# Will this change to a Trainium2 kernel pass its check?

The kernel runs 3 model parts in a row (bitnet, griffin, tinyllama) on the 8 cores of one Trainium2 chip. It is written with Tile and Bass and kept as a source tree under src/, which a build step joins into one file. The check builds it, runs it in the instruction-level simulator with the race detector on, and compares the outputs with a reference. The source before the change passes.

## The change

~~~diff
--- a/src/bitnet/load.py
+++ b/src/bitnet/load.py
@@ -1,5 +1,5 @@
 from concourse import bass
-from src.bitnet.config import CHUNKS, FF_BLOCKS, FF_OWN, HALF_T, KV_OWN, T
+from src.bitnet.config import FF_BLOCKS, FF_OWN, HALF_T, KV_OWN, T
 from src.common.dims import CORES, P, blocks
 def chunks(w, cols):
     return w[:, cols].rearrange("(k p) n -> p k n", p=P)
@@ -7,60 +7,54 @@
     return bass.ds(k.core(k.nc.sync).id * 256, 256)
 def extra(k):
     return bass.ds(k.core(k.nc.sync).quad * P + 2048, P)
-def inputs(k):
-    x = k.ins["bitnet_x"]
+def x_rows(b):
+    a, m = blocks(T)[b]
+    return lambda k, t: [(t[:], k.ins["bitnet_x"][a : a + m, :])]
+def rope(k, t):
+    pieces = []
+    for i, name in enumerate(("bitnet_cos", "bitnet_sin")):
+        pieces += [(t[:, i, :2, :], k.ins[name][:256].rearrange("(b p) n -> p b n", p=P)), (t[:64, i, 2, :], k.ins[name][256:T])]
+    return pieces
+def x_extra(k, t):
+    rows = bass.ds(k.core(k.nc.sync).half * HALF_T, HALF_T)
+    return [(t[:], k.ins["bitnet_x"][rows, extra(k)].rearrange("(b p) n -> p b n", p=80))]
+def square(name, cols):
+    return lambda k, t: [(t[:], chunks(k.ins[name], cols(k)))]
+def up(part):
+    def pieces(k, t):
+        out = []
+        for i, name in enumerate(("bitnet_w_gate", "bitnet_w_up")):
+            w = k.ins[name]
+            rows = w[:2048].rearrange("(r j p) n -> j p r n", j=2, p=P)[part] if part < 2 else chunks(w[2048:], slice(0, FF_OWN))
+            out.append((t[:, :, i * FF_OWN : (i + 1) * FF_OWN], rows))
+        return out
+    return pieces
+def down(cols, tail):
+    def pieces(k, t):
+        w = k.ins["bitnet_w_down"].rearrange("(r f) n -> r f n", f=FF_OWN)
+        if tail:
+            return [(t[:], w[:, FF_BLOCKS * P :, :].rearrange("r p n -> p r n")[:, :, cols(k)])]
+        body = w[:, : FF_BLOCKS * P, :].rearrange("r (j p) n -> p r j n", p=P)
+        return [(t[:, r], body[:, r, :, cols(k)]) for r in range(CORES)]
+    return pieces
+LOADS = {
+    "b_x0": x_rows(0), "b_x1": x_rows(1), "b_x2r": x_rows(2), "b_rope": rope,
+    "b_wkv": lambda k, t: [(t[:, :, s], chunks(k.ins[f"bitnet_w_{n}"], slice(0, KV_OWN))) for s, n in enumerate("kv")],
+    "b_wq": square("bitnet_w_q", own), "b_wqx": square("bitnet_w_q", extra),
+    "b_xown": lambda k, t: [(t[:], k.ins["bitnet_x"][:256, own(k)].rearrange("(b p) n -> p b n", p=P))],
+    "b_xownb": lambda k, t: [(t[:], k.ins["bitnet_x"][256:T, own(k)])], "b_xext": x_extra,
+    "b_wo": square("bitnet_w_o", own), "b_wox": square("bitnet_w_o", extra),
+    "b_wgu0": up(0), "b_wgu1": up(1), "b_wgu2": up(2),
+    "b_wd": down(own, False), "b_wdt": down(own, True), "b_wdx": down(extra, False), "b_wdtx": down(extra, True),
+}
+def gains_in(k):
     k.cols.add("b_ga", k.ins["bitnet_g_a"].rearrange("(k p) -> k p", p=P))
     k.cols.load("rows0", k.nc.scalar)
-    for b, (a, m) in enumerate(blocks(T)):
-        t = k.ar.sb(("b_x0", "b_x1", "b_x2r")[b])
-        k.stream.load(t, [(t[:], x[a : a + m, :])])
-    rope = k.ar.sb("b_rope")
-    pieces = []
-    for i, name in enumerate(("bitnet_cos", "bitnet_sin")):
-        pieces += [(rope[:, i, :2, :], k.ins[name][:256].rearrange("(b p) n -> p b n", p=P)), (rope[:64, i, 2, :], k.ins[name][256:T])]
-    k.stream.load(rope, pieces, "small")
-def residual(k):
-    ar, core, x = k.ar, k.core(k.nc.sync), k.ins["bitnet_x"]
-    a, b, e = ar.sb("b_xown"), ar.sb("b_xownb"), ar.sb("b_xext")
-    k.stream.load(a, [(a[:], x[:256, own(k)].rearrange("(b p) n -> p b n", p=P))])
-    k.stream.load(b, [(b[:], x[256:T, own(k)])])
-    rows = x[bass.ds(core.half * HALF_T, HALF_T), extra(k)]
-    k.stream.load(e, [(e[:], rows.rearrange("(b p) n -> p b n", p=80))])
 def gains(k):
-    gm = k.ins["bitnet_g_m"].rearrange("(k p) -> k p", p=P)
-    k.cols.add("b_gm", gm[bass.ds(k.core(k.nc.sync).id * 2, 2), :])
-    k.cols.add("b_gm", gm[bass.ds(k.core(k.nc.sync).quad + 16, 1), :])
+    gm, core = k.ins["bitnet_g_m"].rearrange("(k p) -> k p", p=P), k.core(k.nc.sync)
+    k.cols.add("b_gm", gm[bass.ds(core.id * 2, 2), :])
+    k.cols.add("b_gm", gm[bass.ds(core.quad + 16, 1), :])
     k.cols.load("rows1", k.nc.sync)
-def kv(k):
-    t = k.ar.sb("b_wkv")
-    k.stream.load(t, [(t[:, :, s], chunks(k.ins[f"bitnet_w_{n}"], slice(0, KV_OWN))) for s, n in enumerate("kv")])
-def queries(k):
-    w = k.ins["bitnet_w_q"]
-    for name, cols in (("b_wq", own(k)), ("b_wqx", extra(k))):
-        k.stream.load(k.ar.sb(name), [(k.ar.sb(name)[:], chunks(w, cols))])
-def out(k):
-    k.stream.load(k.ar.sb("b_wo"), [(k.ar.sb("b_wo")[:], chunks(k.ins["bitnet_w_o"], own(k)))])
-def out_extra(k, after):
-    k.stream.load(k.ar.sb("b_wox"), [(k.ar.sb("b_wox")[:], chunks(k.ins["bitnet_w_o"], extra(k)))], after=after)
-def up(k, part, after=None):
-    t = k.ar.sb(f"b_wgu{part}")
-    pieces = []
-    for i, name in enumerate(("bitnet_w_gate", "bitnet_w_up")):
-        w = k.ins[name]
-        rows = w[:2048].rearrange("(r j p) n -> j p r n", j=2, p=P)[part] if part < 2 else chunks(w[2048:], slice(0, FF_OWN))
-        pieces.append((t[:, :, i * FF_OWN : (i + 1) * FF_OWN], rows))
-    k.stream.load(t, pieces, after=after)
-def down_part(k, name, last, cols, after):
-    w = k.ins["bitnet_w_down"].rearrange("(r f) n -> r f n", f=FF_OWN)
-    body = w[:, : FF_BLOCKS * P, :].rearrange("r (j p) n -> p r j n", p=P)
-    tail = w[:, FF_BLOCKS * P :, :].rearrange("r p n -> p r n")
-    t, u = k.ar.sb(name), k.ar.sb(last)
-    k.stream.load(t, [(t[:, r], body[:, r, :, cols]) for r in range(CORES)], after=after)
-    k.stream.load(u, [(u[:], tail[:, :, cols])], after=after)
-def down(k, after=None):
-    down_part(k, "b_wd", "b_wdt", own(k), after)
-def down_extra(k, after=None):
-    down_part(k, "b_wdx", "b_wdtx", extra(k), after)
 def clear(k):
     nc, ar = k.nc, k.ar
     nc.gpsimd.memset(ar.sb("b_rope")[64:, :, 2, :], 0.0)
--- a/src/common/kit.py
+++ b/src/common/kit.py
@@ -11,11 +11,11 @@
         self.quad = self.id % 4
         self.half = self.id // 4
 class Kit:
-    def __init__(self, tc, stack, ins, outs, arena):
+    def __init__(self, tc, stack, ins, outs, arena, loads):
         self.tc, self.nc, self.ins, self.outs, self.ar = tc, tc.nc, ins, outs, arena
         self.f32, self.cores = F32, {}
         self.ex = Exchange(tc, stack, arena)
-        self.stream = Stream(tc)
+        self.stream = Stream(self, loads)
         self.cols = Columns(tc.nc, arena)
         self.marks = {}
         self.sinks = [RowSink(self, f"rows{i}", out.shape) for i, out in enumerate(outs[:2])]
--- a/src/common/stream.py
+++ b/src/common/stream.py
@@ -10,21 +10,25 @@
     step, n = max(1, ROWS // (rows // out.shape[1])), out.shape[1]
     return [(out[:, a : min(a + step, n)], in_[:, a : min(a + step, n)]) for a in range(0, n, step)]
 class Stream:
-    def __init__(self, tc):
-        self.tc = tc
-        self.sems = {q: [tc.alloc_semaphore(f"{q}{i}", fresh=True) for i in range(n)] for q, n in RING.items()}
+    def __init__(self, k, loads):
+        self.k, self.loads, self.fine = k, loads, False
+        self.sems = {q: [k.tc.alloc_semaphore(f"{q}{i}", fresh=True) for i in range(n)] for q, n in RING.items()}
         self.turn = dict.fromkeys(RING, 0)
-        self.fine = False
-    def load(self, tile, pieces, queue="big", after=None):
-        nc = self.tc.nc
-        engine = nc.sync if queue == "big" else nc.scalar
+    def run(self, *items, after=None, queue="big"):
+        for item in items:
+            self._load(item, after, queue)
+            after = None
+    def _load(self, item, after, queue):
+        tc, tile = self.k.tc, self.k.ar.sb(item)
+        pieces = self.loads[item](self.k, tile)
+        if self.fine:
+            pieces = [piece for pair in pieces for piece in cut(*pair)]
+        engine = tc.nc.sync if queue == "big" else tc.nc.scalar
         sem = self.sems[queue][self.turn[queue] % RING[queue]]
         self.turn[queue] += 1
-        if self.fine:
-            pieces = [piece for pair in pieces for piece in cut(*pair)]
-        with self.tc.tile_critical(done={(sem, 16 * len(pieces)): [tile[:]]}) as section:
+        with tc.tile_critical(done={(sem, 16 * len(pieces)): [tile[:]]}) as section:
             for out, in_ in pieces:
                 engine.dma_start(out=out, in_=in_).then_inc(sem, 16)
         if after is not None:
-            wait_for(self.tc, section, after, "the exchange goes first")
+            wait_for(tc, section, self.k.marks[after], "the exchange goes first")
 
--- a/src/griffin/load.py
+++ b/src/griffin/load.py
@@ -1,10 +1,10 @@
 from src.common.dims import P
 from src.griffin.config import TAPS
 COLUMNS = ("g_a", "b_y", "b_u", "rate", "b_r", "b_i", "b_o", "g_m")
-def weight(k, t, name, after=None):
-    w = k.ins["griffin_" + name].rearrange("(k p) n -> p k n", p=P)
-    t = k.ar.sb(t)
-    k.stream.load(t, [(t[:], w)], after=after)
+WEIGHTS = {"wu": "u", "wy": "y", "wr": "r", "wi": "i", "wo": "o", "wg": "mgate", "wm": "mup", "wd": "mdown"}
+def weight(name):
+    return lambda k, t: [(t[:], k.ins[name].rearrange("(k p) n -> p k n", p=P))]
+LOADS = {f"g_{item}": weight(f"griffin_w_{name}") for item, name in WEIGHTS.items()}
 def columns(k):
     for name in COLUMNS:
         k.cols.add("g_" + name, k.ins["griffin_" + name].rearrange("(j p) -> j p", p=P))
--- a/src/main.py
+++ b/src/main.py
@@ -1,4 +1,5 @@
 from contextlib import ExitStack
+from src.bitnet.load import LOADS as b_loads
 from src.bitnet.plan import BANKS as b_banks
 from src.bitnet.plan import ITEMS as BITNET
 from src.common import consts
@@ -7,9 +8,11 @@
 from src.common.exchange import ITEMS as EXCHANGE
 from src.common.kit import Kit
 from src.common.stages import LAST
+from src.griffin.load import LOADS as g_loads
 from src.griffin.plan import BANKS as g_banks
 from src.griffin.plan import ITEMS as GRIFFIN
 from src.schedule import run
+from src.tinyllama.load import LOADS as t_loads
 from src.tinyllama.plan import BANKS as t_banks
 from src.tinyllama.plan import ITEMS as TINYLLAMA
 EIGHT = ("core_a", "core_b", "hbm")
@@ -27,5 +30,5 @@
 def tile_stack_bitnet_griffin_tinyllama_kernel(tc, ins, outs):
     with ExitStack() as stack:
         arena = Arena(tc, stack, consts.items(LAST) + EXCHANGE + BITNET + GRIFFIN + TINYLLAMA, {**WARM, **b_banks, **g_banks, **t_banks})
-        run(Kit(tc, stack, ins, outs, arena))
+        run(Kit(tc, stack, ins, outs, arena, {**b_loads, **g_loads, **t_loads}))
 
--- a/src/schedule.py
+++ b/src/schedule.py
@@ -14,20 +14,20 @@
 from src.tinyllama import out as t_out
 from src.tinyllama import qkv as t_qkv
 def start(k):
-    nc = k.nc
+    nc, stream = k.nc, k.stream
     for engine in (nc.vector, nc.scalar):
         k.read_index(engine)
     nc.scalar.preload_act_table(ACT.Exp)
     consts.make(nc, k.ar)
     load.clear(k)
-    load.inputs(k)
+    load.gains_in(k)
+    stream.run("b_x0", "b_x1", "b_x2r")
+    stream.run("b_rope", queue="small")
     k.read_index(nc.sync, nc.gpsimd)
     consts.warm(nc, k.ar, "warm7", 30)
-    load.kv(k)
-    load.queries(k)
-    load.residual(k)
+    stream.run("b_wkv", "b_wq", "b_wqx", "b_xown", "b_xownb", "b_xext")
     load.gains(k)
-    load.out(k)
+    stream.run("b_wo")
     attend.masks(k)
 def later_columns(k):
     g_load.columns(k)
@@ -46,9 +46,7 @@
     norm_in.turn_x(k)
     norm_in.stats(k)
     qkv.kv(k)
-    load.out_extra(k, k.marks["kv"])
-    for part in range(2):
-        load.up(k, part)
+    k.stream.run("b_wox", "b_wgu0", "b_wgu1", after="kv")
     norm_in.rope_tables(k)
     weave = Weave()
     weave.add(qkv.queries(k, 0) + qkv.queries(k, 1))
@@ -61,40 +59,33 @@
     k.cols.turn("rows1", "b_s")
     attend.run(k, weave)
     k.stream.fine = True
-    load.up(k, 2, k.marks["mix"])
+    k.stream.run("b_wgu2", after="mix")
     consts.warm(k.nc, k.ar, "warm7", 8)
     out.run(k)
-    load.down(k, k.marks["x2"])
-    load.down_extra(k)
-    for t, name in (("g_wu", "w_u"), ("g_wy", "w_y")):
-        g_load.weight(k, t, name)
+    k.stream.run("b_wd", "b_wdt", "b_wdx", "b_wdtx", "g_wu", "g_wy", after="x2")
     later_columns(k)
     up.pack_tails(k)
     consts.warm(k.nc, k.ar, "warm4", 6)
     up.run(k)
-    for t, name in (("g_wr", "w_r"), ("g_wi", "w_i"), ("g_wo", "w_o")):
-        g_load.weight(k, t, name, k.marks["hid"])
+    k.stream.run("g_wr", "g_wi", "g_wo", after="hid")
     k.cols.turn("rows", "g_stat")
     tables_of_all(k)
     down.run(k, enter.ready)
-    g_load.weight(k, "g_wg", "w_mgate", k.marks["y0"])
+    k.stream.run("g_wg", after="y0")
     k.nc.scalar.preload_act_table(ACT.Gelu_apprx_tanh)
 def griffin(k):
     for h in range(2):
         proj.run(k, h)
     k.nc.scalar.preload_act_table(ACT.Exp)
-    t_load.cache(k, "t_k", "tinyllama_k_past", k.marks["u"])
-    g_load.weight(k, "g_wm", "w_mup")
+    k.stream.run("t_k", "g_wm", after="u")
     for h in range(2):
         gates.run(k, h)
-    g_load.weight(k, "g_wd", "w_mdown", k.marks["g"])
+    k.stream.run("g_wd", after="g")
     for h in range(2):
         cache.turn_keys(k, range(4 * h, 4 * h + 4))
         g_out.run(k, h)
     cache.turn_keys(k, range(8, 12))
-    t_load.cache(k, "t_v", "tinyllama_v_past", k.marks["x2b"])
-    for t, name in (("t_wk1", "k"), ("t_wv", "v"), ("t_wq", "q")):
-        t_load.weight(k, t, name)
+    k.stream.run("t_v", "t_wk1", "t_wv", "t_wq", after="x2b")
     down.rows(k)
     down.send(k)
     for h in range(2):
@@ -103,7 +94,7 @@
     g_down.run(k, 0, lambda k, j: None)
     g_down.rows(k, 0)
     g_down.run(k, 1, t_enter.ready)
-    t_load.weight(k, "t_wo", "o", k.marks["y1"])
+    k.stream.run("t_wo", after="y1")
     k.nc.scalar.preload_act_table(ACT.Exp)
 def tinyllama(k):
     t_enter.mine(k)
--- a/src/tinyllama/load.py
+++ b/src/tinyllama/load.py
@@ -1,15 +1,20 @@
 from src.common.dims import P
 from src.tinyllama.config import E, SC
-def weight(k, t, name, after=None):
-    t = k.ar.sb(t)
-    k.stream.load(t, [(t[:], k.ins["tinyllama_w_" + name].rearrange("(k p) n -> p k n", p=P))], after=after)
+def weight(name):
+    return lambda k, t: [(t[:], k.ins["tinyllama_w_" + name].rearrange("(k p) n -> p k n", p=P))]
+def cache(name):
+    def pieces(k, t):
+        past = k.ins[f"tinyllama_{name}_past"]
+        assert tuple(past.shape) == (24, 1, 640, 64), past.shape
+        return [(t[:], past[:, 0].rearrange("b (p c) e -> p b (c e)", c=SC))]
+    return pieces
+LOADS = {
+    "t_wq": weight("q"), "t_wk1": weight("k"), "t_wv": weight("v"), "t_wo": weight("o"),
+    "t_k": cache("k"), "t_v": cache("v"),
+}
 def double_keys(k):
     for h in range(2):
         k.nc.gpsimd.tensor_copy(k.ar.sb("t_wk")[:, :, h * E : h * E + E], k.ar.sb("t_wk1")[:])
-def cache(k, t, name, after=None):
-    past, t = k.ins[name], k.ar.sb(t)
-    assert tuple(past.shape) == (24, 1, 640, 64), past.shape
-    k.stream.load(t, [(t[:], past[:, 0].rearrange("b (p c) e -> p b (c e)", c=SC))], after=after)
 def columns(k):
     k.cols.add("t_g_a", k.ins["tinyllama_g_a"].rearrange("(j p) -> j p", p=P))
     for name in ("cos", "sin"):
~~~

## Review

The change moves the stream's loads into tables and gives only the first item of a group its wait. This asks what wait_for does, how the ring of semaphores is chosen, and how pieces are cut in the old stream.

~~~text
$ cat -n src/common/stream.py | sed -n '1,40p'
1	from src.common.order import wait_for
2	RING = {"big": 6, "small": 12}
3	ROWS = 512
4	def cut(out, in_):
5	    rows = 1
6	    for d in out.shape[:-1]:
7	        rows *= d
8	    if rows <= ROWS or len(out.shape) < 3:
9	        return [(out, in_)]
10	    step, n = max(1, ROWS // (rows // out.shape[1])), out.shape[1]
11	    return [(out[:, a : min(a + step, n)], in_[:, a : min(a + step, n)]) for a in range(0, n, step)]
12	class Stream:
13	    def __init__(self, tc):
14	        self.tc = tc
15	        self.sems = {q: [tc.alloc_semaphore(f"{q}{i}", fresh=True) for i in range(n)] for q, n in RING.items()}
16	        self.turn = dict.fromkeys(RING, 0)
17	        self.fine = False
18	    def load(self, tile, pieces, queue="big", after=None):
19	        nc = self.tc.nc
20	        engine = nc.sync if queue == "big" else nc.scalar
21	        sem = self.sems[queue][self.turn[queue] % RING[queue]]
22	        self.turn[queue] += 1
23	        if self.fine:
24	            pieces = [piece for pair in pieces for piece in cut(*pair)]
25	        with self.tc.tile_critical(done={(sem, 16 * len(pieces)): [tile[:]]}) as section:
26	            for out, in_ in pieces:
27	                engine.dma_start(out=out, in_=in_).then_inc(sem, 16)
28	        if after is not None:
29	            wait_for(self.tc, section, after, "the exchange goes first")
~~~

The diff rewrites the load calls in schedule.py. This asks in which order the old file issues loads, marks and compute stages, so that each grouped load can be placed.

~~~text
$ cat -n src/schedule.py | sed -n '1,80p'
1	from src.bitnet import attend, down, load, norm_in, out, qkv, up
2	from src.common import consts
3	from src.common.dims import ACT
4	from src.common.weave import Weave
5	from src.griffin import down as g_down
6	from src.griffin import enter, gates, proj, rates
7	from src.griffin import load as g_load
8	from src.griffin import out as g_out
9	from src.griffin import up as g_up
10	from src.tinyllama import attend as t_attend
11	from src.tinyllama import cache, tables
12	from src.tinyllama import enter as t_enter
13	from src.tinyllama import load as t_load
14	from src.tinyllama import out as t_out
15	from src.tinyllama import qkv as t_qkv
16	def start(k):
17	    nc = k.nc
18	    for engine in (nc.vector, nc.scalar):
19	        k.read_index(engine)
20	    nc.scalar.preload_act_table(ACT.Exp)
21	    consts.make(nc, k.ar)
22	    load.clear(k)
23	    load.inputs(k)
24	    k.read_index(nc.sync, nc.gpsimd)
25	    consts.warm(nc, k.ar, "warm7", 30)
26	    load.kv(k)
27	    load.queries(k)
28	    load.residual(k)
29	    load.gains(k)
30	    load.out(k)
31	    attend.masks(k)
32	def later_columns(k):
33	    g_load.columns(k)
34	    t_load.columns(k)
35	    k.cols.load("rows", k.nc.gpsimd)
36	def tables_of_all(k):
37	    rates.columns(k)
38	    proj.zero_pad(k)
39	    proj.tap_matrices(k)
40	    tables.rotation(k)
41	    tables.masks(k)
42	    tables.zero_queries(k)
43	def bitnet(k):
44	    start(k)
45	    k.cols.turn("rows0", "warm7")
46	    norm_in.turn_x(k)
47	    norm_in.stats(k)
48	    qkv.kv(k)
49	    load.out_extra(k, k.marks["kv"])
50	    for part in range(2):
51	        load.up(k, part)
52	    norm_in.rope_tables(k)
53	    weave = Weave()
54	    weave.add(qkv.queries(k, 0) + qkv.queries(k, 1))
55	    weave.rest()
56	    norm_in.residual(k)
57	    weave.add(qkv.queries(k, 2))
58	    qkv.pick(k)
59	    weave.fill(2)
60	    qkv.turn_keys(k)
61	    k.cols.turn("rows1", "b_s")
62	    attend.run(k, weave)
63	    k.stream.fine = True
64	    load.up(k, 2, k.marks["mix"])
65	    consts.warm(k.nc, k.ar, "warm7", 8)
66	    out.run(k)
67	    load.down(k, k.marks["x2"])
68	    load.down_extra(k)
69	    for t, name in (("g_wu", "w_u"), ("g_wy", "w_y")):
70	        g_load.weight(k, t, name)
71	    later_columns(k)
72	    up.pack_tails(k)
73	    consts.warm(k.nc, k.ar, "warm4", 6)
74	    up.run(k)
75	    for t, name in (("g_wr", "w_r"), ("g_wi", "w_i"), ("g_wo", "w_o")):
76	        g_load.weight(k, t, name, k.marks["hid"])
77	    k.cols.turn("rows", "g_stat")
78	    tables_of_all(k)
79	    down.run(k, enter.ready)
80	    g_load.weight(k, "g_wg", "w_mgate", k.marks["y0"])
~~~

The old loads took a mark by value and the new ones look it up by name. This asks where marks are written and where wait_for, tile_critical and stream.load occur in src/.

~~~text
$ grep -rnE 'marks|wait_for|tile_critical|stream\.|def sb' src
src/griffin/gates.py:37:        k.marks["g"] = k.ex.gather(k.ex.view("ex_a", OWN)[:, :, slot(h)], mine)
src/griffin/proj.py:57:    k.marks["u"] = k.ex.gather(k.ex.view("ex_b", OWN, 4096)[:, :, slot(h)], mine)
src/griffin/enter.py:15:    k.marks["y0"] = k.ex.gather(k.ex.view("ex_b", OWN)[:, :, at], ar.sb("g_xg")[:, at])
src/griffin/up.py:31:        k.marks["hid"] = k.ex.gather(landing(k, h)[:, :, at], hid[:, at])
src/griffin/load.py:7:    k.stream.load(t, [(t[:], w)], after=after)
src/griffin/out.py:16:            k.marks["x2b"] = k.ex.gather(k.ex.view("ex_b", OWN)[:, :, slot(h)], mine)
src/schedule.py:49:    load.out_extra(k, k.marks["kv"])
src/schedule.py:63:    k.stream.fine = True
src/schedule.py:64:    load.up(k, 2, k.marks["mix"])
src/schedule.py:67:    load.down(k, k.marks["x2"])
src/schedule.py:76:        g_load.weight(k, t, name, k.marks["hid"])
src/schedule.py:80:    g_load.weight(k, "g_wg", "w_mgate", k.marks["y0"])
src/schedule.py:86:    t_load.cache(k, "t_k", "tinyllama_k_past", k.marks["u"])
src/schedule.py:90:    g_load.weight(k, "g_wd", "w_mdown", k.marks["g"])
src/schedule.py:95:    t_load.cache(k, "t_v", "tinyllama_v_past", k.marks["x2b"])
src/schedule.py:106:    t_load.weight(k, "t_wo", "o", k.marks["y1"])
src/common/kit.py:20:        self.marks = {}
src/common/arena.py:45:    def sb(self, name):
src/common/stream.py:1:from src.common.order import wait_for
src/common/stream.py:25:        with self.tc.tile_critical(done={(sem, 16 * len(pieces)): [tile[:]]}) as section:
src/common/stream.py:29:            wait_for(self.tc, section, after, "the exchange goes first")
src/common/order.py:4:def wait_for(tc, later, earlier, reason):
src/common/exchange.py:3:from src.common.order import wait_for
src/common/exchange.py:25:            wait_for(self.tc, self.cc.last_trigger, after, "the landing bytes are free")
src/tinyllama/enter.py:12:        k.marks["y1"] = k.ex.gather(k.ex.view("ex_b", 2 * B), ar.sb("t_xg")[:].rearrange("p j b -> p (j b)"))
src/tinyllama/load.py:5:    k.stream.load(t, [(t[:], k.ins["tinyllama_w_" + name].rearrange("(k p) n -> p k n", p=P))], after=after)
src/tinyllama/load.py:12:    k.stream.load(t, [(t[:], past[:, 0].rearrange("b (p c) e -> p b (c e)", c=SC))], after=after)
src/bitnet/up.py:49:    k.marks["hid"] = k.ex.gather(k.ex.view("ex_t", T, rows=FF_TAIL), ar.sb("b_hidt")[:])
src/bitnet/attend.py:74:            k.marks["mix"] = k.ex.gather(k.ex.view("ex_a", OWN)[:, :, PARTS[j]], k.ar.sb("b_mix")[:, PARTS[j]])
src/bitnet/load.py:16:        k.stream.load(t, [(t[:], x[a : a + m, :])])
src/bitnet/load.py:21:    k.stream.load(rope, pieces, "small")
src/bitnet/load.py:25:    k.stream.load(a, [(a[:], x[:256, own(k)].rearrange("(b p) n -> p b n", p=P))])
src/bitnet/load.py:26:    k.stream.load(b, [(b[:], x[256:T, own(k)])])
src/bitnet/load.py:28:    k.stream.load(e, [(e[:], rows.rearrange("(b p) n -> p b n", p=80))])
src/bitnet/load.py:36:    k.stream.load(t, [(t[:, :, s], chunks(k.ins[f"bitnet_w_{n}"], slice(0, KV_OWN))) for s, n in enumerate("kv")])
src/bitnet/load.py:40:        k.stream.load(k.ar.sb(name), [(k.ar.sb(name)[:], chunks(w, cols))])
src/bitnet/load.py:42:    k.stream.load(k.ar.sb("b_wo"), [(k.ar.sb("b_wo")[:], chunks(k.ins["bitnet_w_o"], own(k)))])
src/bitnet/load.py:44:    k.stream.load(k.ar.sb("b_wox"), [(k.ar.sb("b_wox")[:], chunks(k.ins["bitnet_w_o"], extra(k)))], after=after)
src/bitnet/load.py:52:    k.stream.load(t, pieces, after=after)
src/bitnet/load.py:58:    k.stream.load(t, [(t[:, r], body[:, r, :, cols]) for r in range(CORES)], after=after)
(43 lines in all)
~~~

Kit line 20 sets marks before any load, so the name lookup has its dictionary. This asks how the arena places tiles and whether the order in which sb is called decides anything.

~~~text
$ cat -n src/common/arena.py | sed -n '1,80p'
1	from dataclasses import dataclass
2	from src.common.dims import row_bytes
3	SBUF_BYTES = 190 * 1024
4	BANK_BYTES = 2048
5	BANKS = 8
6	ALIGN = 64
7	@dataclass(frozen=True)
8	class Item:
9	    name: str
10	    shape: tuple
11	    dtype: object
12	    first: int
13	    last: int
14	    copies: int = 1
15	    def one(self):
16	        return -(-row_bytes(self.shape, self.dtype) // ALIGN) * ALIGN
17	    def bytes(self):
18	        return self.one() * self.copies
19	def pack(items):
20	    placed, offsets = [], {}
21	    for it in sorted(items, key=lambda i: (-i.bytes(), i.first, i.name)):
22	        live = sorted((o, o + n) for o, n, a, b in placed if a <= it.last and it.first <= b)
23	        at = 0
24	        for lo, hi in live:
25	            if lo - at >= it.bytes():
26	                break
27	            at = max(at, hi)
28	        assert at + it.bytes() <= SBUF_BYTES, f"arena: no room for {it.name} at {at}, {it.bytes()} bytes"
29	        assert it.name not in offsets, f"arena: {it.name} is listed twice"
30	        offsets[it.name] = at
31	        placed.append((at, it.bytes(), it.first, it.last))
32	    return offsets
33	class Arena:
34	    def __init__(self, tc, stack, items, banks):
35	        self.items = {it.name: it for it in items}
36	        self.offsets = pack(items)
37	        self.pool = stack.enter_context(tc.sbuf_pool(name="arena", bufs=1))
38	        self.banks = stack.enter_context(tc.psum_pool(name="banks", bufs=1))
39	        self.plan = banks
40	        self.tiles, self.turn, self.made = {}, {}, 0
41	    def _tile(self, it, copy):
42	        self.made += 1
43	        tag = f"{it.name}_{self.made}"
44	        return self.pool.tile(list(it.shape), it.dtype, name=tag, tag=tag, offset=self.offsets[it.name] + copy * it.one())
45	    def sb(self, name):
46	        if name not in self.tiles:
47	            self.tiles[name] = self._tile(self.items[name], 0)
48	        return self.tiles[name]
49	    def next(self, name):
50	        it = self.items[name]
51	        n = self.turn.get(name, 0)
52	        self.turn[name] = n + 1
53	        return self._tile(it, n % it.copies)
54	    def bank(self, name, i, shape, dtype):
55	        k = self.plan[name][i % len(self.plan[name])]
56	        assert k * BANK_BYTES + row_bytes(shape, dtype) <= BANKS * BANK_BYTES, shape
57	        self.made += 1
58	        tag = f"bank{k}_{self.made}"
59	        return self.banks.tile(list(shape), dtype, name=tag, tag=tag, offset=k * BANK_BYTES)
~~~

Stream line 29 passes the section, the mark and a reason to wait_for. This asks what kind of edge wait_for adds.

~~~text
$ cat -n src/common/order.py | sed -n '1,30p'
1	from concourse import mybir
2	def _inst(x):
3	    return x if isinstance(x, mybir.Instruction) else x.ins
4	def wait_for(tc, later, earlier, reason):
5	    info = mybir.DependencyInfo(mybir.DependencyClass.Sync, mybir.DependencyReason.DATA)
6	    tc.add_manual_dep(_inst(later), _inst(earlier).name, info, reason=reason)
~~~

Lines 80 to 106 of schedule.py hold the rest of the griffin and tinyllama loads named by the grep. This asks for their order around the marks u, g, x2b and y1.

~~~text
$ cat -n src/schedule.py | sed -n '80,130p'
80	    g_load.weight(k, "g_wg", "w_mgate", k.marks["y0"])
81	    k.nc.scalar.preload_act_table(ACT.Gelu_apprx_tanh)
82	def griffin(k):
83	    for h in range(2):
84	        proj.run(k, h)
85	    k.nc.scalar.preload_act_table(ACT.Exp)
86	    t_load.cache(k, "t_k", "tinyllama_k_past", k.marks["u"])
87	    g_load.weight(k, "g_wm", "w_mup")
88	    for h in range(2):
89	        gates.run(k, h)
90	    g_load.weight(k, "g_wd", "w_mdown", k.marks["g"])
91	    for h in range(2):
92	        cache.turn_keys(k, range(4 * h, 4 * h + 4))
93	        g_out.run(k, h)
94	    cache.turn_keys(k, range(8, 12))
95	    t_load.cache(k, "t_v", "tinyllama_v_past", k.marks["x2b"])
96	    for t, name in (("t_wk1", "k"), ("t_wv", "v"), ("t_wq", "q")):
97	        t_load.weight(k, t, name)
98	    down.rows(k)
99	    down.send(k)
100	    for h in range(2):
101	        g_up.run(k, h)
102	    t_load.double_keys(k)
103	    g_down.run(k, 0, lambda k, j: None)
104	    g_down.rows(k, 0)
105	    g_down.run(k, 1, t_enter.ready)
106	    t_load.weight(k, "t_wo", "o", k.marks["y1"])
107	    k.nc.scalar.preload_act_table(ACT.Exp)
108	def tinyllama(k):
109	    t_enter.mine(k)
110	    g_down.rows(k, 1)
111	    g_down.send(k)
112	    t_enter.rstd(k)
113	    t_qkv.queries(k)
114	    t_qkv.keys(k)
115	    t_qkv.values(k)
116	    for sink, out in zip(k.sinks, k.outs):
117	        sink.store(out)
118	    t_attend.run(k)
119	    t_out.send_mix(k)
120	    t_out.project(k)
121	    t_out.finish(k)
122	def run(k):
123	    with k.tc.manual_schedule():
124	        bitnet(k)
125	        griffin(k)
126	        tinyllama(k)
~~~

Wait_for adds one manual Sync edge, and schedule.py line 123 puts all stages under manual_schedule. The load order in the diff matches the old one. The change evaluates own(k) or extra(k) once for each of the pieces of down. This asks where partition_id and the scalar expressions of an index are defined in the libraries, and whether each use takes a register.

~~~text
$ grep -rnE 'def partition_id|class ScalarValue|def __floordiv__|def __mod__|def ds\(|def tile_critical' lib/concourse
(library or docs, not printed)
~~~

Down now builds its column expression in a loop over CORES. This asks what docs/ says of registers for dynamic slices, of manual order and of manual dependencies.

~~~text
$ grep -rnE 'manual_schedule|add_manual_dep|out of registers|fresh=|free register|tile_critical|registers' docs
(library or docs, not printed)
~~~

Lines 118 to 184 of 02-tile.md are among those where the grep found the rules on critical sections and manual order. This asks what done= promises and how a repeated semaphore is ordered.

~~~text
$ cat -n docs/trainium-docs/programming-models/02-tile.md | sed -n '112,190p'
(library or docs, not printed)
~~~

02-tile.md says that, for sections with done=, Tile holds back an increment of a listed semaphore, unless it comes from another core, until the count of the section before is complete, and that each instruction in the body is held until prior work on the tensors it touches is done. A manual_schedule region without engines= keeps every engine in written order. LOADS tables now run functions at module load: x_rows goes through blocks(T) while the file loads. This asks how build.py orders modules.

~~~text
$ cat -n src/build.py | sed -n '155,225p'
155	LOADED = {}
156	
157	
158	def load(name):
159	    if name not in LOADED:
160	        if not path_of(name).exists():
161	            sys.exit(f"no such module: {name}")
162	        LOADED[name] = Module(name)
163	        for m in LOADED[name].imports:
164	            load(m)
165	    return LOADED[name]
166	
167	
168	def main():
169	    load("src.main")
170	    for m in LOADED.values():
171	        for n in m.tree.body:
172	            if n not in m.drop:
173	                m.visit(n, [], True)
174	
175	    def needs(a, b, seen):  # whether loading a needs b loaded first
176	        seen.add(a)
177	        return any(x == b or (x not in seen and needs(x, b, seen)) for x in LOADED[a].strong - {a})
178	
179	    order, begun = [], set()
180	
181	    def place(name):
182	        begun.add(name)
183	        m = LOADED[name]
184	        for x in (*m.imports, *sorted(m.strong)):
185	            if x not in begun and (x in m.strong or not any(needs(x, y, set()) for y in begun - set(order))):
186	                place(x)
187	        order.append(name)
188	
189	    for name in ["src.main", *LOADED]:
190	        if name not in begun:
191	            place(name)
192	    out, where = ['"""Built by src/build.py from the modules under src/: edit those."""', "from __future__ import annotations"], []
193	    for name in order:
194	        out.append(f"# ---- {name}")
195	        where.append((len(out), name.replace(".", "/") + ".py"))
196	        out += LOADED[name].joined()
197	    target = Path(sys.argv[1]) if len(sys.argv) > 1 else SRC.parent / f"tile_{NAME}.py"
198	    text = "\n".join(out) + "\n"
199	    compile(text, str(target), "exec")
200	    target.write_text(text)
201	    Path("lines_" + target.name + ".json").write_text(json.dumps(where))
202	    print(f"{target.name}: {len(order)} modules, {len(out)} lines")
203	
204	
205	if __name__ == "__main__":
206	    main()
~~~

The grep of the libraries found __floordiv__ and __mod__ in expressions_rust.pyi. This asks whether the arithmetic in own and extra emits instructions or holds a register.

~~~text
$ cat -n lib/concourse/expressions_rust.pyi | sed -n '12,91p'
(library or docs, not printed)
~~~

The list so far shows the marks kv and x2 used in schedule.py, lines 49 and 67, but not the lines that set them. This asks where those two names are set.

~~~text
$ grep -rnE 'marks|"x2"|"kv"|ex\.gather|ex\.send' src/bitnet
src/bitnet/up.py:49:    k.marks["hid"] = k.ex.gather(k.ex.view("ex_t", T, rows=FF_TAIL), ar.sb("b_hidt")[:])
src/bitnet/up.py:53:    k.ex.gather(landing[:, :, j * T : (j + 1) * T], hid)
src/bitnet/attend.py:74:            k.marks["mix"] = k.ex.gather(k.ex.view("ex_a", OWN)[:, :, PARTS[j]], k.ar.sb("b_mix")[:, PARTS[j]])
src/bitnet/load.py:36:    k.stream.load(t, [(t[:, :, s], chunks(k.ins[f"bitnet_w_{n}"], slice(0, KV_OWN))) for s, n in enumerate("kv")])
src/bitnet/qkv.py:13:    k.marks["kv"] = k.ex.gather(k.ex.view("ex_b", 6 * KV_OWN), own[:].rearrange("p b n -> p (b n)"))
src/bitnet/out.py:16:        k.marks["x2"] = k.ex.gather(landing[:, :, PARTS[j]], x2g[j])
~~~

The last lines showed kv set at qkv.py line 13 and x2 at out.py line 16; earlier looks showed lazy-looking scalar expressions. Whether the extra column expressions take registers was not shown. This asks whether the changed kernel passes.

## Verdict

1. The change puts loads into LOADS tables and gives only the first item of a group its mark. b_wdt, g_wi and g_wo lose a wait; tiles, sources, pieces and load order match the old ones.
2. Lost waits: before, b_wdt, g_wi and g_wo each had an edge of their own (order.py line 6). Now only b_wd and g_wr, the first items of their groups, carry one. Schedule.py line 123 keeps every engine in written order, and these loads all go through nc.sync (stream.py line 20), so the later DMAs still issue behind the mark. Tile adds the data waits on reused bytes.
3. Semaphores: the ring turns in the same order with the same counts per section; Tile makes an increment wait for the previous section's count. No other increment can reach a wait.
4. Memory: offsets come from pack over the items (arena.py lines 19-32), which the change leaves alone; b_xownb, b_xext, b_wdt and b_wdtx are created slightly later, still before their load.
5. Marks: kv (qkv.py line 13) and x2 (out.py line 16) are looked up at the same places as before. The fine flag is set before b_wgu2 as before.
6. Build: src.common.dims, imported by src.bitnet.load, is placed first, so blocks exists when x_rows(0) runs.
7. Weighs most, still open: down builds its column expression once per rank on the sync engine. The stubs suggest a symbolic value, likely without extra registers. The kernel likely passes.

Forecast: passes.

## The check

~~~text
tile_stack_bitnet_griffin_tinyllama.py: 43 modules, 1582 lines
Relative error of output 0 in the simulator: 5.188e-03
Relative error of output 1 in the simulator: 6.708e-03
Relative error of output 2 in the simulator: 6.786e-03
1 passed
~~~

## What the pass rests on

The check passed, with the three outputs within 6.8e-03. The values in done= count every piece, which lets readers wait for whole tiles. This asks when the simulator raises a SemaphoreRace rather than a RaceCondition.

~~~text
$ grep -rnE 'SemaphoreRace|RaceCondition|semaphore race' lib/concourse
(library or docs, not printed)
~~~

The tile b_wkv is filled by two pieces and b_rope by four. This asks which lines of src/bitnet read them first.

~~~text
$ grep -rnE 'b_wkv|b_rope' src/bitnet
src/bitnet/norm_in.py:36:                nc.tensor.transpose(ps[64 * h : 64 * h + 64, a : a + m], ar.sb("b_rope")[:m, i, b, :], ar.sb("ident")[:m, :m])
src/bitnet/plan.py:10:    Item("b_wkv", (P, CHUNKS, 2, KV_OWN), BF, LOAD, B_KV),
src/bitnet/plan.py:20:    Item("b_rope", (P, 2, 3, 64), BF, LOAD, B_Q),
src/bitnet/load.py:41:    "b_x0": x_rows(0), "b_x1": x_rows(1), "b_x2r": x_rows(2), "b_rope": rope,
src/bitnet/load.py:42:    "b_wkv": lambda k, t: [(t[:, :, s], chunks(k.ins[f"bitnet_w_{n}"], slice(0, KV_OWN))) for s, n in enumerate("kv")],
src/bitnet/load.py:60:    nc.gpsimd.memset(ar.sb("b_rope")[64:, :, 2, :], 0.0)
src/bitnet/qkv.py:8:    w, own = ar.sb("b_wkv"), ar.sb("b_kvrow")
src/bitnet/qkv.py:28:    cos, sin = (ar.sb("b_rope")[:, i].unsqueeze(2).broadcast_to([P, 3, 2, 64]) for i in range(2))
~~~

The same question of race kinds has a side in the documents. This asks what docs/ says of a wait that several DMAs can satisfy.

~~~text
$ grep -rnE 'SemaphoreRace|RaceCondition|semaphore race|race detector' docs
(library or docs, not printed)
~~~

The stubs make SemaphoreRace a kind of RaceCondition. qkv.py line 8 takes b_wkv, norm_in.py line 36 reads b_rope. This asks what the check reports if a tile counts as loaded at 16 while its section adds 16 for each piece.

Each section lists its tile at 16 for every piece, counted after the cut, so a reader waits until the last piece has landed. For a section of several pieces the patch keeps the total listed with no tiles and lists the tile at 16 alone; with one piece both keys are the same and the tile stays listed at its total. For b_wkv with two pieces and b_rope with four, 16 can then come from any one of the pieces. A reader in norm_in.py line 36 or a user of b_wkv in qkv.py can start on unfinished bytes, so the race detector should stop the run.

~~~diff
--- a/src/common/stream.py
+++ b/src/common/stream.py
@@ -26,7 +26,7 @@
         engine = tc.nc.sync if queue == "big" else tc.nc.scalar
         sem = self.sems[queue][self.turn[queue] % RING[queue]]
         self.turn[queue] += 1
-        with tc.tile_critical(done={(sem, 16 * len(pieces)): [tile[:]]}) as section:
+        with tc.tile_critical(done={(sem, 16 * len(pieces)): [], (sem, 16): [tile[:]]}) as section:
             for out, in_ in pieces:
                 engine.dma_start(out=out, in_=in_).then_inc(sem, 16)
         if after is not None:
~~~

The build succeeds and the run ends in a SemaphoreRace on a wait of 16 for one of the ring's semaphores, likely the one of b_rope or b_wkv.

~~~text
tile_stack_bitnet_griffin_tinyllama.py: 43 modules, 1582 lines
E   concourse.bass_interp.WorkerRaceCondition: Worker process crashed during simulation: 1 (exit code 1), 2 (exit code 1), 3 (exit code 1), 4 (exit code 1), 5 (exit code 1), 6 (exit code 1), 7 (exit code 1), 8 (exit code 1)
E   Worker 1 raised bass_rust.SemaphoreRace: PE (I-367) waits for semaphore $104 big3 >= 16, which can be met by SP (I-199) (incremented it to 16) and also by SP (I-200) (incremented it to 32): on hardware the wait may pass after either.
E   (The other workers' errors are in this exception's `raised`, and on stderr.)
1 failed
~~~

## Why

The change regroups the loads in src/schedule.py, so that b_wdt, g_wi and g_wo lose their own waits. They still go through nc.sync behind b_wd and g_wr, which wait for x2 and hid, inside the manual_schedule region. The changed kernel passed, but no run removed this order, so the runs do not isolate what it protects. The try altered only done= in src/common/stream.py, where the change keeps 16 times the number of pieces. With every tile listed at 16, worker 1 raised SemaphoreRace: PE's wait for big3 >= 16 could be met by SP I-199 or I-200. By load order, big3 first serves b_wkv, which has two pieces. In these runs, tiles listed at their section's full count passed, while listing a tile of several pieces at 16 let two increments meet one wait.

Read before the verdict: src/common/stream.py:1-40, src/schedule.py:1-80, src/common/arena.py:1-80, src/common/order.py:1-30, src/schedule.py:80-130, docs/trainium-docs/programming-models/02-tile.md:112-190, src/build.py:155-225, lib/concourse/expressions_rust.pyi:12-91.
